# Will this change to a Trainium2 kernel pass its check?

The kernel runs 3 model parts in a row (loftr, citri, dsdec) on the 8 cores of one Trainium2 chip. It is written with Tile and Bass and kept as a source tree under src/, which a build step joins into one file. The check builds it, runs it in the instruction-level simulator with the race detector on, and compares the outputs with a reference. The source before the change passes.

## The change

~~~diff
--- a/src/common/arena.py
+++ b/src/common/arena.py
@@ -33,7 +33,7 @@
 ACT3 = [
     ("x3f", [128, 8, 48], F32), ("x3", [128, 8, 48], BF), ("x3q", [128, 8, 48], BF), ("xg", [128, 16, 48], BF), ("r3", [128, 48], F32), ("r3c", [48, 1], F32),
     ("qn", [128, 2, 48], BF), ("qr", [64, 2, 48], BF), ("qs", [128, 8, 10, 6], BF), ("qall", [128, 8, 10, 6], BF), ("qpad", [128, 5, 6, 32], BF),
-    ("kvs", [48, 72], BF), ("kvall", [6, 8, 72], BF), ("latn", [6, 576], BF), ("lsq", [6, 4], F32), ("lat0", [128, 6, 512], BF), ("krt", [64, 6], BF),
+    ("kvs", [48, 72], BF), ("kvall", [6, 8, 72], BF), ("latn", [6, 576], BF), ("lsq", [6, 4], F32), ("latz", [128, 6, 512], BF), ("krt", [64, 6], BF),
     ("P", [96, 2, 513], BF), ("smx", [96, 2, 8], F32), ("PT", [128, 2, 5, 96], BF), ("ctxT", [128, 4, 96], BF),
     ("y2T", [128, 16, 48], BF), ("y2r", [48, 2048], BF), ("rotT", [64, 6, 513], BF),
 ]
@@ -47,10 +47,10 @@
 W1B = [("wdown", [128, 16, 1024], BF)]
 W1C = [("wgate", [128, 16, 384], BF), ("wupg", [128, 16, 384], BF)]
 W2 = [("wup", [128, 8, 2048], BF)]
-W2B = [("wuv", [128, 4, 2048], BF), ("wo3", [128, 16, 256], BF), ("hidall", [128, 8, 144], BF), ("fall", [128, 8, 96], BF)]
+W2B = [*((f"wuv{b}", [128, 2048], BF) for b in range(4)), ("wo3", [128, 16, 256], BF), ("hidall", [128, 8, 144], BF), ("fall", [128, 8, 96], BF)]
 DIAG = [("diag", [128, 8, 11, 128], BF)]
 DIAGB = [("latT", [128, 6, 4, 513], BF)]
-OWN = [("wq3", [128, 16, 384], BF), ("wsq", [128, 8, 128], BF), ("wex", [128, 1024], BF), ("lat", [128, 6, 4, 512], BF), ("rot", [128, 6, 4, 64], BF),
+OWN = [("wq3", [128, 16, 384], BF), ("wsq", [128, 8, 128], BF), ("wex", [128, 1024], BF), *((f"lat{b}", [128, 4, 512], BF) for b in range(6)), ("rot", [128, 6, 4, 64], BF),
        ("wkv", [128, 16, 72], BF), ("wuk", [128, 4, 2, 128], BF), ("wukT", [128, 2, 512], BF)]
 LATE = [("wdown3", [128, 24, 256], BF)]
 def plan():
@@ -82,6 +82,7 @@
         self.slab = nc.alloc_sbuf_tensor("slab", [128, (END - BASE) // 2 - 64], BF)
         for name, (offset, shape, dtype) in spots.items():
             setattr(self, name, nc.alloc_sbuf_tensor_at(name, shape, dtype, offset=offset))
+        self.lat, self.wuv = [getattr(self, f"lat{b}") for b in range(6)], [getattr(self, f"wuv{b}") for b in range(4)]
         self.bank = [nc.alloc_psum_tensor(f"bank{i}", [128, 512], F32) for i in range(BANKS)]
     def pick(self, names, banks):
         return [getattr(self, n)[:] for n in names.split()] + [self.bank[int(b)][:] for b in banks]
--- a/src/common/kernel.py
+++ b/src/common/kernel.py
@@ -10,6 +10,7 @@
         self.a = Arena(tc.nc)
         self.pe, self.act, self.dve, self.pool = (tc.alloc_semaphore(f"at_{n}") for n in Counts._fields)
         self.ring = [tc.alloc_semaphore(f"ring{i}") for i in range(RING)]
+        self.go = tc.alloc_semaphore("go")
         self.small = [tc.alloc_semaphore(f"small{i}") for i in range(13)]
         self.fin = [tc.alloc_semaphore(f"fin{i}") for i in range(9)]
         self.far = [tc.alloc_semaphore(f"far{i}", fresh=True) for i in range(3)]
--- a/src/common/stream.py
+++ b/src/common/stream.py
@@ -9,6 +9,7 @@
         sp.dma_start(out=out, in_=src).then_inc(k.ring[i % RING], 16)
 def wait(engine, k, i):
     engine.wait_ge(k.ring[i % RING], 16 * (i // RING + 1))
-def behind(k, source):
-    k.nc.sync.clobber_nop([k.nc.sync.lower_ap(source[:])])
+def behind(k, i):
+    k.nc.gpsimd.nop().then_inc(k.go, 1)
+    k.nc.sync.wait_ge(k.go, i)
 
--- a/src/dsdec/attend.py
+++ b/src/dsdec/attend.py
@@ -43,7 +43,7 @@
                 b, cols = 3 * t + i, slice(c * 128, c * 128 + 128)
                 out = a.f32(c // 2)[:, (c % 2) * 96 + b * 16:(c % 2) * 96 + b * 16 + 16]
                 for j in range(5):
-                    rows = a.lat[:, b, j, cols] if j < 4 else a.lat0[:, b, cols]
+                    rows = a.lat[b][:, j, cols] if j < 4 else a.latz[:, b, cols]
                     ins = nc.tensor.matmul(out, rows, a.PT[:, t, j, 32 * i:32 * i + 16], start=j == 0, stop=j == 4)
             if t and c % 2:
                 ins.then_inc(k.pe, 1)
@@ -59,7 +59,7 @@
     nc.tensor.wait_ge(k.dve, n.dve)
     for h in range(16):
         for c in range(4):
-            ins = nc.tensor.matmul(a.f32(2)[:, h * 6:h * 6 + 6], a.wuv[:, c, h * 128:h * 128 + 128], a.ctxT[:, c, h:96:16], start=c == 0, stop=c == 3)
+            ins = nc.tensor.matmul(a.f32(2)[:, h * 6:h * 6 + 6], a.wuv[c][:, h * 128:h * 128 + 128], a.ctxT[:, c, h:96:16], start=c == 0, stop=c == 3)
     ins.then_inc(k.pe, 1)
     nc.vector.wait_ge(k.pe, n.pe + 1)
     nc.vector.tensor_copy(a.mixs[:].rearrange("p h b -> p (h b)"), a.f32(2)[:, 0:96]).then_inc(mark, 1)
--- a/src/dsdec/cache.py
+++ b/src/dsdec/cache.py
@@ -23,7 +23,7 @@
             for c in range(2):
                 for j in range(4):
                     at = 128 * (2 * h + c)
-                    ins = nc.tensor.transpose(bank[:, c * 512 + j * 128:c * 512 + j * 128 + 128], a.lat[:, b, j, at:at + 128], a.ident[:])
+                    ins = nc.tensor.transpose(bank[:, c * 512 + j * 128:c * 512 + j * 128 + 128], a.lat[b][:, j, at:at + 128], a.ident[:])
             ins.then_inc(k.pe, 1)
             engine, copy, sem = ((nc.scalar, nc.scalar.copy, k.act), (nc.vector, nc.vector.tensor_copy, k.dve))[h]
             engine.wait_ge(k.pe, n.pe + 2 * i + h + 1)
--- a/src/dsdec/latent.py
+++ b/src/dsdec/latent.py
@@ -11,7 +11,7 @@
     nc.vector.wait_ge(k.act, n.act + 3)
     nc.vector.scalar_tensor_tensor(a.latn[:, 0:512], kv[:, 0:512], a.lsq[:, 2:3], a.gc[:], OP.mult, OP.mult).then_inc(k.dve, 1)
     nc.scalar.wait_ge(k.dve, n.dve + 1)
-    nc.scalar.dma_start(out=a.lat0[0:1], in_=a.latn[:, 0:512]).then_inc(sent, 16)
+    nc.scalar.dma_start(out=a.latz[0:1], in_=a.latn[:, 0:512]).then_inc(sent, 16)
     nc.tensor.transpose(a.bf(0)[0:64, 24:30], kv[:, 512:576], a.ident[0:6, 0:6])
     nc.tensor.wait_ge(k.dve, n.dve + 1)
     for c in range(4):
--- a/src/dsdec/load.py
+++ b/src/dsdec/load.py
@@ -27,7 +27,7 @@
     return n._replace(dve=n.dve + 3, pool=n.pool + 3)
 def blank(k, n):
     a = k.a
-    for t in (a.qs[:], a.qpad[:], a.lat0[:], a.PT[:, :, 4, :]):
+    for t in (a.qs[:], a.qpad[:], a.latz[:], a.PT[:, :, 4, :]):
         k.nc.gpsimd.memset(t, 0.0).then_inc(k.pool, 1)
     return n._replace(pool=n.pool + 4)
 def pads(k, n):
@@ -35,11 +35,11 @@
         k.nc.gpsimd.memset(t[:, :, 352:384], 0.0).then_inc(k.pool, 1)
     return n._replace(pool=n.pool + 2)
 def cache(k, b):
-    return k.a.lat[:, b], k.ins["dsdec_lat_past"][b].rearrange("(p j) c -> p j c", p=128), ()
+    return k.a.lat[b][:], k.ins["dsdec_lat_past"][b].rearrange("(p j) c -> p j c", p=128), ()
 def columns_of(k, tile, name):
     return tile[:, :, 0:352], k.ins["dsdec_w_" + name].rearrange("(b p) c -> p b c", p=128), ()
 def values(k, b):
-    return k.a.wuv[:, b, :], k.ins["dsdec_w_uv"].rearrange("(b p) h e -> p b (h e)", p=128)[:, b], ()
+    return k.a.wuv[b][:], k.ins["dsdec_w_uv"].rearrange("(b p) h e -> p b (h e)", p=128)[:, b], ()
 def second(k):
     a, ins = k.a, k.ins
     return [(a.wq3[:], ins["dsdec_w_q"].rearrange("(b p) c -> p b c", p=128), ()), (a.wuk[:], ins["dsdec_w_uk"].rearrange("(b p) h e -> p b h e", p=128), ()),
--- a/src/schedule.py
+++ b/src/schedule.py
@@ -40,7 +40,7 @@
 def second(k, n):
     a = k.a
     with section(k, 1, "01234567", "ident e0 ones5 ones10 eps edge sall sn sd qT neg mixT x brow wo x1b mu1 c1 c1q rs2 h2 gb1 vc1 vc2 diag wmup hid1 wmdown wup "
-                 "wdown wsq wex y0c y0o y0r vr3 vc3 csb cs turn ub mu2 c2 c2q rs3 h3 gb2 hid2 yT ysum ysb wq3 wkv wuk wukT lat latT qs qpad lat0 PT ssend",
+                 "wdown wsq wex y0c y0o y0r vr3 vc3 csb cs turn ub mu2 c2 c2q rs3 h3 gb2 hid2 yT ysum ysb wq3 wkv wuk wukT lat0 lat1 lat2 latT qs qpad latz PT",
                  (1, 3, a.e2s[:])):
         n = load3.columns(k, n)
         n = mlp.bias(k, n)
@@ -53,7 +53,7 @@
         n = u = mlp.up(k, n)
         n = load3.turn(k, n)
         n = mlp.down(k, n)
-        stream.behind(k, a.ssend)
+        stream.behind(k, 1)
         stream.run(k, load.WMUP, load.weights(k, "w_mup", "w_mdown"))
         stream.run(k, load2.WUP, load2.second(k, (q.pe, o.pe, u.pe, n.pe)))
         n = conv.edges(k, n)
@@ -74,14 +74,14 @@
     return n
 def third(k, n):
     a = k.a
-    with section(k, 2, "01234567", "ident ones5 eps e2r sq sqb vc2 gl wex x3f x3 yT y0o y1T y1r x3q xg vc3 r3 r3c ones10 wq3 wkv qn qr turn wukT lat rot latT rotT "
-                 "wgate wupg wuv e2s", (2, 1, a.kvs[:]), (3, 2, a.qs[:])):
+    with section(k, 2, "01234567", "ident ones5 eps e2r sq sqb vc2 gl wex x3f x3 yT y0o y1T y1r x3q xg vc3 r3 r3c ones10 wq3 wkv qn qr turn wukT rot latT rotT "
+                 "wgate wupg lat3 lat4 lat5 wuv0 wuv1 wuv2", (2, 1, a.kvs[:]), (3, 2, a.qs[:])):
         n = gate.excite(k, n)
         consts.warm(k, 0, 16)
         n = gate.forward(k, n)
         n = query3.norm(k, n)
         n = load3.pads(k, n)
-        stream.behind(k, a.e2s)
+        stream.behind(k, 2)
         stream.run(k, load3.LAT + 3, load3.third(k))
         n = q = query3.project(k, n, k.mark[2])
         n = query3.absorb(k, n, k.mark[3])
@@ -92,11 +92,11 @@
         close(k, n, k.fin[2])
     return n
 def fourth(k, n):
-    with section(k, 3, "01234567", "ident eps qall qpad kvall latn lsq gc krt turn latT rotT lat0 P smx PT lat ctxT wuv wo3 wgate wupg fall y1r qs",
+    with section(k, 3, "01234567", "ident eps qall qpad kvall latn lsq gc krt turn latT rotT latz P smx PT lat0 lat1 lat2 lat3 lat4 lat5 ctxT wuv0 wuv1 wuv2 wuv3 wo3 wgate wupg fall y1r",
                  (4, 1, k.a.mixs[:]), (8, 1, k.y0[:, :]), rows=k.y1):
         n = final.blank(k, n)
         n = p = attend.pack(k, n)
-        stream.behind(k, k.a.qs)
+        stream.behind(k, 3)
         stream.run(k, load3.WUV + 3, load3.fourth(k))
         out2.send(k, k.y1[:, :], (), k.far[1], k.sent[1], k.own[1])
         exchange.landed(k, k.y0, k.far[0], 3, (k.own[0], 48), k.mark[8])
@@ -139,8 +139,8 @@
         exchange.landed(k, k.y1, k.far[1], 2, (k.own[1], 32), k.mark[9])
         close(k, n, k.fin[4])
     ffn3.gather_o(k)
-    with section(k, 5, "235", "oall x3 xn xnq vc3 xg2 ones11 eps r4 wgate wupg wdown3 gt ut tt os", (6, 1, k.a.hid3[:])):
-        stream.behind(k, k.a.os)
+    with section(k, 5, "235", "oall x3 xn xnq vc3 xg2 ones11 eps r4 wgate wupg wdown3 gt ut tt", (6, 1, k.a.hid3[:])):
+        stream.behind(k, 4)
         stream.run(k, load3.WDOWN, load3.sixth(k))
         n = ffn3.norm(k, n)
         n = ffn3.gate(k, n, k.mark[6])
~~~

## Review

The change splits lat and wuv into per-index tensors, renames lat0 to latz, and replaces clobber_nop in stream.behind with a counting semaphore go. What does src/common/stream.py do in run, wait and behind?

~~~text
$ cat -n src/common/stream.py | sed -n '1,20p'
1	from src.common.kernel import RING
2	def run(k, first, loads):
3	    sp = k.nc.sync
4	    for i, (out, src, credits) in enumerate(loads, first):
5	        if i >= RING:
6	            sp.wait_ge(k.ring[i % RING], 16 * (i // RING))
7	        for sem, value in credits:
8	            sp.wait_ge(sem, value)
9	        sp.dma_start(out=out, in_=src).then_inc(k.ring[i % RING], 16)
10	def wait(engine, k, i):
11	    engine.wait_ge(k.ring[i % RING], 16 * (i // RING + 1))
12	def behind(k, source):
13	    k.nc.sync.clobber_nop([k.nc.sync.lower_ap(source[:])])
~~~

stream.py lines 2 to 13 show run issuing each load on nc.sync after its credits and, from index RING on, a ring wait, and behind placing a clobber nop on the sync engine; what depends on it was not shown there. How does src/schedule.py place sections, loads, behind and close?

~~~text
$ cat -n src/schedule.py | sed -n '1,75p'
1	from src.citri import conv, ffn, gate
2	from src.citri import load as load2
3	from src.citri import norm as norm2
4	from src.citri import out as out2
5	from src.common import consts, exchange, softmax, stream
6	from src.common.kernel import CLOSERS, START, close
7	from src.dsdec import attend, cache, final, latent
8	from src.dsdec import ffn as ffn3
9	from src.dsdec import load as load3
10	from src.dsdec import query as query3
11	from src.dsdec.config import SCALE
12	from src.loftr import kv, load, mlp, norm, oproj, out, query, state
13	def section(k, i, banks, names, *ready, rows=None):
14	    done = {(k.fin[i], CLOSERS): k.a.pick(names, banks) + ([rows[:, :]] if rows else [])} | {(k.mark[m], value): [tensor] for m, value, tensor in ready}
15	    return k.tc.tile_critical(name=f"section{i}", done=done)
16	def first(k):
17	    with section(k, 0, "01234567", "ident ones5 ones10 ones11 e0 eps edge x vr1 vr1b brow vc1 xh st1 mv1 rs1 hT neg ek kk vv qT sn sd wk wv wq wo "
18	                 "vr2 vr2b vc2 gl vr3 gc csb", (0, 4, k.a.ssend[:])):
19	        load.start(k)
20	        n = consts.fixed(k, START)
21	        k.nc.tensor.wait_ge(k.dve, 1)
22	        consts.warm(k, 3, 60)
23	        n = h = norm.first(k, n)
24	        n = p = kv.project(k, n, 0, h)
25	        n = h = norm.second(k, n)
26	        n = kv.counts(k, n)
27	        n = kv.activate(k, n, 0, p.pe)
28	        n = p = kv.project(k, n, 1, h)
29	        n = kv.activate(k, n, 1, p.pe)
30	        n = kv.state(k, n, k.mark[0])
31	        n = query.project(k, n)
32	        n = load2.taps(k, n)
33	        n = load2.columns(k, n)
34	        n = load.columns(k, n)
35	        n = consts.means(k, n)
36	        n = state.blank(k, n)
37	        consts.warm(k, 3, 24)
38	        close(k, n, k.fin[0])
39	    return n
40	def second(k, n):
41	    a = k.a
42	    with section(k, 1, "01234567", "ident e0 ones5 ones10 eps edge sall sn sd qT neg mixT x brow wo x1b mu1 c1 c1q rs2 h2 gb1 vc1 vc2 diag wmup hid1 wmdown wup "
43	                 "wdown wsq wex y0c y0o y0r vr3 vc3 csb cs turn ub mu2 c2 c2q rs3 h3 gb2 hid2 yT ysum ysb wq3 wkv wuk wukT lat latT qs qpad lat0 PT ssend",
44	                 (1, 3, a.e2s[:])):
45	        n = load3.columns(k, n)
46	        n = mlp.bias(k, n)
47	        n = norm2.bias(k, n)
48	        n = conv.diagonals(k, n, range(8))
49	        n = state.total(k, n)
50	        n = q = query.mix(k, n)
51	        n = o = oproj.run(k, n)
52	        n = mlp.norm(k, n)
53	        n = u = mlp.up(k, n)
54	        n = load3.turn(k, n)
55	        n = mlp.down(k, n)
56	        stream.behind(k, a.ssend)
57	        stream.run(k, load.WMUP, load.weights(k, "w_mup", "w_mdown"))
58	        stream.run(k, load2.WUP, load2.second(k, (q.pe, o.pe, u.pe, n.pe)))
59	        n = conv.edges(k, n)
60	        load3.latent(k)
61	        n = c = conv.run(k, n)
62	        n = r = out.turn(k, n)
63	        n = load3.blank(k, n)
64	        n = norm2.run(k, n, c.pe)
65	        n = ffn.up(k, n)
66	        stream.run(k, load3.WQ, load3.second(k))
67	        n = out.copy(k, n, r.pe)
68	        n = ffn.down(k, n)
69	        n = gate.squeeze(k, n, k.mark[1])
70	        n = cache.keys(k, n)
71	        n = cache.latents(k, n, 0, ((3, 5, 7), (4, 6, 1)), ((k.act, n.act), (k.dve, n.dve)))
72	        consts.warm(k, 0, 20)
73	        close(k, n, k.fin[1])
74	    return n
75	def third(k, n):
~~~

What do the later sections of src/schedule.py, from the third to the last, list as tiles and how do they order loads and waits?

~~~text
$ cat -n src/schedule.py | sed -n '75,154p'
75	def third(k, n):
76	    a = k.a
77	    with section(k, 2, "01234567", "ident ones5 eps e2r sq sqb vc2 gl wex x3f x3 yT y0o y1T y1r x3q xg vc3 r3 r3c ones10 wq3 wkv qn qr turn wukT lat rot latT rotT "
78	                 "wgate wupg wuv e2s", (2, 1, a.kvs[:]), (3, 2, a.qs[:])):
79	        n = gate.excite(k, n)
80	        consts.warm(k, 0, 16)
81	        n = gate.forward(k, n)
82	        n = query3.norm(k, n)
83	        n = load3.pads(k, n)
84	        stream.behind(k, a.e2s)
85	        stream.run(k, load3.LAT + 3, load3.third(k))
86	        n = q = query3.project(k, n, k.mark[2])
87	        n = query3.absorb(k, n, k.mark[3])
88	        n = o = out2.own(k, n)
89	        n = cache.latents(k, n, 3, ((2, 3, 4), (5, 6, 0)), ((k.act, q.act), (k.dve, q.dve), (k.mark[2], 1), (k.mark[3], 2)))
90	        n = cache.rotary(k, n, (7, 3, 5))
91	        n = out2.turn(k, n, o.dve)
92	        close(k, n, k.fin[2])
93	    return n
94	def fourth(k, n):
95	    with section(k, 3, "01234567", "ident eps qall qpad kvall latn lsq gc krt turn latT rotT lat0 P smx PT lat ctxT wuv wo3 wgate wupg fall y1r qs",
96	                 (4, 1, k.a.mixs[:]), (8, 1, k.y0[:, :]), rows=k.y1):
97	        n = final.blank(k, n)
98	        n = p = attend.pack(k, n)
99	        stream.behind(k, k.a.qs)
100	        stream.run(k, load3.WUV + 3, load3.fourth(k))
101	        out2.send(k, k.y1[:, :], (), k.far[1], k.sent[1], k.own[1])
102	        exchange.landed(k, k.y0, k.far[0], 3, (k.own[0], 48), k.mark[8])
103	        k.nc.tensor.wait_ge(k.act, p.act)
104	        k.nc.tensor.wait_ge(k.dve, p.dve)
105	        n = a = attend.scores(k, n, 0, 1)
106	        n = b = attend.scores(k, n, 1, 1)
107	        n = latent.run(k, n, k.small[10])
108	        k.nc.tensor.wait_ge(k.dve, n.dve)
109	        n = c = attend.scores(k, n, 0, 0)
110	        n = d = attend.scores(k, n, 1, 0)
111	        shifted = []
112	        for t, counts in enumerate(((a.pe, c.pe), (b.pe, d.pe))):
113	            n = softmax.shift(k, n, attend.spans(k, t), k.a.smx[:, t, :], SCALE, counts)
114	            shifted.append(n.dve)
115	        for t in range(2):
116	            n = w = attend.weights(k, n, t, shifted[t])
117	            n = e = softmax.divide(k, n, k.a.P[:, t, :], k.a.smx[:, t, :], w.act)
118	            n = attend.turn(k, n, t, e.dve)
119	        n = attend.context(k, n, k.small[10])
120	        n = attend.mix(k, n, k.mark[4])
121	        close(k, n, k.fin[3])
122	    return n
123	def run(k):
124	    n = first(k)
125	    state.gather(k)
126	    n = second(k, n)
127	    gate.gather(k)
128	    k.tc.no_sync_barrier()
129	    with k.tc.tile_critical(name="rows", done={(k.mark[10], 1): [k.y0[:, :], k.a.y0r[:]]}):
130	        out.send(k, k.y0[:, :], (), k.far[0], k.sent[0], k.own[0])
131	        k.nc.gpsimd.nop().then_inc(k.mark[10], 1)
132	    n = third(k, n)
133	    query3.scatter(k)
134	    n = fourth(k, n)
135	    sent = ffn3.gather_mix(k)
136	    exchange.store(k, k.y0, k.outs[0], sent)
137	    with section(k, 4, "4", "wo3 mixall", (5, 1, k.a.os[:]), (9, 1, k.y1[:, :])):
138	        n = ffn3.oproj(k, n, k.mark[5])
139	        exchange.landed(k, k.y1, k.far[1], 2, (k.own[1], 32), k.mark[9])
140	        close(k, n, k.fin[4])
141	    ffn3.gather_o(k)
142	    with section(k, 5, "235", "oall x3 xn xnq vc3 xg2 ones11 eps r4 wgate wupg wdown3 gt ut tt os", (6, 1, k.a.hid3[:])):
143	        stream.behind(k, k.a.os)
144	        stream.run(k, load3.WDOWN, load3.sixth(k))
145	        n = ffn3.norm(k, n)
146	        n = ffn3.gate(k, n, k.mark[6])
147	        close(k, n, k.fin[5])
148	    sent = ffn3.gather_hidden(k)
149	    exchange.store(k, k.y1, k.outs[1], sent)
150	    with section(k, 6, "014", "hidall wdown3 fall fs xn y2T y2r ident"):
151	        n = d = ffn3.down(k, n)
152	        final.send(k, d)
153	        n = final.total(k, n)
154	        close(k, n, k.fin[6])
~~~

schedule.py lines 56 to 143 show behind placed between earlier work and loads in sections 1, 2, 3 and 5; the changed lists drop ssend, e2s, qs and os. Hazards: early loads over live bytes, tensor slots reused, go counts, and pool order. Where does src/common/arena.py place each tensor, and which share bytes?

~~~text
$ cat -n src/common/arena.py | sed -n '1,80p'
1	from src.common.ops import BF, F32
2	BASE, END = 16640, 229344
3	BANKS = 8
4	def lay(base, *items):
5	    out = {}
6	    for name, shape, dtype in items:
7	        size = 4 if dtype == F32 else 2
8	        for n in shape[1:]:
9	            size *= n
10	        out[name] = (base, shape, dtype)
11	        base += -(-size // 32) * 32
12	    return out, base
13	CONST = [
14	    ("ident", [128, 128], BF), ("ones5", [128, 128], BF), ("ones10", [128, 128], BF), ("ones11", [128, 128], BF),
15	    ("e0", [128, 182], BF), ("edge", [128, 4], F32), ("eps", [128, 2], F32), ("brow", [128, 4, 512], BF),
16	    ("vr1", [8, 128], BF), ("vr1b", [20, 128], BF), ("vc1", [128, 28], F32), ("vr2", [88, 128], BF), ("vr2b", [57, 128], BF), ("vc2", [128, 145], F32),
17	    ("vr3", [32, 128], BF), ("vc3", [128, 32], F32), ("turn", [64, 64], BF), ("gc", [6, 512], BF), ("cs", [64, 2], F32), ("csb", [64, 2], BF),
18	]
19	ACT1 = [
20	    ("x", [128, 2, 512], BF), ("xh", [128, 2, 512], BF), ("st1", [128, 2, 6], F32), ("mv1", [128, 2, 2], F32), ("rs1", [128, 2], F32),
21	    ("hT", [128, 4, 182], BF), ("neg", [128, 2, 512], F32), ("ek", [128, 2, 512], BF), ("kk", [128, 2, 512], BF), ("vv", [128, 2, 4, 129], BF),
22	    ("ssend", [128, 4, 65], BF), ("sall", [128, 8, 260], BF), ("sn", [128, 4, 128], BF), ("sd", [128, 4, 128], BF),
23	    ("qT", [128, 4, 182], BF), ("mixT", [128, 4, 182], BF), ("x1b", [128, 4, 182], BF), ("c1", [128, 4, 182], BF), ("c1q", [128, 4, 182], BF),
24	    ("mu1", [128, 182], F32), ("rs2", [128, 182], F32), ("h2", [128, 4, 183], BF), ("gb1", [128, 8], F32), ("hid1", [128, 8, 182], BF),
25	]
26	KEEP = [("y0c", [128, 4, 182], BF), ("y0o", [128, 4, 160], BF), ("y0r", [128, 2, 512], BF)]
27	ACT2 = [
28	    ("ub", [128, 8, 128], BF), ("c2", [128, 8, 128], BF), ("c2q", [128, 8, 128], BF), ("mu2", [128, 128], F32), ("rs3", [128, 128], F32), ("h3", [128, 8, 129], BF), ("gb2", [128, 16], F32),
29	    ("hid2", [128, 16, 128], BF), ("yT", [128, 8, 128], BF), ("ysum", [128, 8], F32), ("ysb", [128, 8], BF),
30	    ("e2s", [128, 73], BF), ("e2r", [128, 8, 73], BF), ("sq", [128, 4], F32), ("sqb", [128, 1], BF), ("gl", [128, 3, 8], F32),
31	    ("y1T", [128, 8, 128], BF), ("y1r", [128, 1024], BF),
32	]
33	ACT3 = [
34	    ("x3f", [128, 8, 48], F32), ("x3", [128, 8, 48], BF), ("x3q", [128, 8, 48], BF), ("xg", [128, 16, 48], BF), ("r3", [128, 48], F32), ("r3c", [48, 1], F32),
35	    ("qn", [128, 2, 48], BF), ("qr", [64, 2, 48], BF), ("qs", [128, 8, 10, 6], BF), ("qall", [128, 8, 10, 6], BF), ("qpad", [128, 5, 6, 32], BF),
36	    ("kvs", [48, 72], BF), ("kvall", [6, 8, 72], BF), ("latn", [6, 576], BF), ("lsq", [6, 4], F32), ("lat0", [128, 6, 512], BF), ("krt", [64, 6], BF),
37	    ("P", [96, 2, 513], BF), ("smx", [96, 2, 8], F32), ("PT", [128, 2, 5, 96], BF), ("ctxT", [128, 4, 96], BF),
38	    ("y2T", [128, 16, 48], BF), ("y2r", [48, 2048], BF), ("rotT", [64, 6, 513], BF),
39	]
40	ACT3B = [
41	    ("mixs", [128, 16, 6], BF), ("mixall", [128, 8, 96], BF), ("os", [128, 2, 48], BF), ("oall", [128, 8, 96], BF),
42	    ("xn", [128, 16, 48], F32), ("xnq", [128, 16, 48], BF), ("xg2", [128, 16, 48], BF), ("r4", [128, 48], F32),
43	    ("gt", [128, 3, 48], F32), ("tt", [128, 3, 48], F32), ("ut", [128, 3, 48], F32), ("hid3", [128, 3, 48], BF), ("fs", [128, 96], BF),
44	]
45	W1 = [("wk", [128, 4, 512], BF), ("wv", [128, 4, 512], BF), ("wq", [128, 4, 512], BF), ("wo", [128, 4, 512], BF),
46	      ("wmup", [128, 4, 1024], BF), ("wmdown", [128, 8, 512], BF)]
47	W1B = [("wdown", [128, 16, 1024], BF)]
48	W1C = [("wgate", [128, 16, 384], BF), ("wupg", [128, 16, 384], BF)]
49	W2 = [("wup", [128, 8, 2048], BF)]
50	W2B = [("wuv", [128, 4, 2048], BF), ("wo3", [128, 16, 256], BF), ("hidall", [128, 8, 144], BF), ("fall", [128, 8, 96], BF)]
51	DIAG = [("diag", [128, 8, 11, 128], BF)]
52	DIAGB = [("latT", [128, 6, 4, 513], BF)]
53	OWN = [("wq3", [128, 16, 384], BF), ("wsq", [128, 8, 128], BF), ("wex", [128, 1024], BF), ("lat", [128, 6, 4, 512], BF), ("rot", [128, 6, 4, 64], BF),
54	       ("wkv", [128, 16, 72], BF), ("wuk", [128, 4, 2, 128], BF), ("wukT", [128, 2, 512], BF)]
55	LATE = [("wdown3", [128, 24, 256], BF)]
56	def plan():
57	    spots, marks = {}, {}
58	    def put(mark, base, items, room=None):
59	        got, end = lay(base, *items)
60	        assert room is None or end <= base + room, (mark, end - base, room)
61	        spots.update(got)
62	        marks[mark] = end
63	        return end
64	    a = put("const", BASE, CONST)
65	    b = max(put("act1", a, ACT1), put("act3", a, ACT3))
66	    c = put("keep", b, KEEP)
67	    d = put("act2", c, ACT2)
68	    put("act3b", c, ACT3B, 12832)
69	    e = put("w1", d, W1)
70	    put("w1b", d, W1B, e - d)
71	    put("w1c", d, W1C, e - d)
72	    f = put("w2", e, W2)
73	    put("w2b", e, W2B, f - e)
74	    g = max(put("diag", f, DIAG), put("diagb", f, DIAGB))
75	    put("own", g, OWN)
76	    put("late", g, LATE, 12288)
77	    return spots, marks
78	class Arena:
79	    def __init__(self, nc):
80	        spots, marks = plan()
~~~

schedule.py lines 57, 58, 66, 85, 100 and 144 name load functions of the load modules. Which tensors do src/dsdec/load.py's lists fill, in which order, and with which credits?

~~~text
$ cat -n src/dsdec/load.py | sed -n '1,80p'
1	from src.common import consts
2	from src.common.ops import OP
3	WQ, WUK, LAT, ROT, WUV, WO, WGATE, WUP, WDOWN = 14, 15, 16, 22, 23, 27, 28, 29, 30
4	def vectors(k):
5	    a, ins, sp = k.a, k.ins, k.nc.sync
6	    consts.rows(sp, k.small[3], a.vr3, [ins["dsdec_g_a"], ins["dsdec_g_m"]])
7	    sp.dma_start(out=a.gc[:], in_=ins["dsdec_g_c"].rearrange("(o c) -> o c", o=1).broadcast_to([6, 512])).then_inc(k.small[3], 16)
8	    for i, name in enumerate(("dsdec_cos", "dsdec_sin")):
9	        for h in range(2):
10	            sp.dma_start(out=a.csb[32 * h:32 * h + 32, i:i + 1], in_=ins[name].rearrange("o c -> c o")).then_inc(k.small[3], 16)
11	def columns(k, n):
12	    k.nc.tensor.wait_ge(k.small[3], 112)
13	    return consts.turn(k, n, k.a.vr3, 32, 7, k.a.vc3[:])
14	def turn(k, n):
15	    nc, a = k.nc, k.a
16	    nc.gpsimd.memset(a.turn[:], 0.0).then_inc(k.pool, 1)
17	    for i, (base, fill) in enumerate(((-32, 1.0), (32, -1.0))):
18	        nc.gpsimd.wait_ge(k.pool, n.pool + i + 1)
19	        nc.gpsimd.affine_select(out=a.turn[:], in_=a.turn[:], compare_op=OP.not_equal, fill=fill, base=base, pattern=[[1, 64]], channel_multiplier=-1).then_inc(k.pool, 1)
20	    nc.vector.wait_ge(k.small[3], 112)
21	    nc.vector.tensor_copy(a.cs[:], a.csb[:]).then_inc(k.dve, 1)
22	    nc.vector.wait_ge(k.dve, n.dve + 1)
23	    nc.vector.wait_ge(k.pool, n.pool + 3)
24	    nc.vector.tensor_scalar(a.turn[:], a.turn[:], a.cs[:, 1:2], None, OP.mult).then_inc(k.dve, 1)
25	    nc.vector.wait_ge(k.dve, n.dve + 2)
26	    nc.vector.scalar_tensor_tensor(a.turn[:], a.ident[0:64, 0:64], a.cs[:, 0:1], a.turn[:], OP.mult, OP.add).then_inc(k.dve, 1)
27	    return n._replace(dve=n.dve + 3, pool=n.pool + 3)
28	def blank(k, n):
29	    a = k.a
30	    for t in (a.qs[:], a.qpad[:], a.lat0[:], a.PT[:, :, 4, :]):
31	        k.nc.gpsimd.memset(t, 0.0).then_inc(k.pool, 1)
32	    return n._replace(pool=n.pool + 4)
33	def pads(k, n):
34	    for t in (k.a.wgate, k.a.wupg):
35	        k.nc.gpsimd.memset(t[:, :, 352:384], 0.0).then_inc(k.pool, 1)
36	    return n._replace(pool=n.pool + 2)
37	def cache(k, b):
38	    return k.a.lat[:, b], k.ins["dsdec_lat_past"][b].rearrange("(p j) c -> p j c", p=128), ()
39	def columns_of(k, tile, name):
40	    return tile[:, :, 0:352], k.ins["dsdec_w_" + name].rearrange("(b p) c -> p b c", p=128), ()
41	def values(k, b):
42	    return k.a.wuv[:, b, :], k.ins["dsdec_w_uv"].rearrange("(b p) h e -> p b (h e)", p=128)[:, b], ()
43	def second(k):
44	    a, ins = k.a, k.ins
45	    return [(a.wq3[:], ins["dsdec_w_q"].rearrange("(b p) c -> p b c", p=128), ()), (a.wuk[:], ins["dsdec_w_uk"].rearrange("(b p) h e -> p b h e", p=128), ()),
46	            *(cache(k, b) for b in range(3))]
47	def latent(k):
48	    k.nc.scalar.dma_start(out=k.a.wkv[:], in_=k.ins["dsdec_w_kv"].rearrange("(b p) c -> p b c", p=128)).then_inc(k.small[12], 16)
49	def third(k):
50	    rot = k.ins["dsdec_rot_past"].rearrange("b (p j) c -> p b j c", p=128)
51	    return [*(cache(k, b) for b in range(3, 6)), (k.a.rot[:], rot, ()), *(values(k, b) for b in range(3))]
52	def fourth(k):
53	    return [values(k, 3), (k.a.wo3[:], k.ins["dsdec_w_o"].rearrange("(b p) c -> p b c", p=128), ()), columns_of(k, k.a.wgate, "gate"), columns_of(k, k.a.wupg, "up")]
54	def sixth(k):
55	    w = k.ins["dsdec_w_down"].rearrange("(r i) c -> i r c", r=8)
56	    t = k.a.wdown3[:].rearrange("p (r o) c -> p r o c", o=3)
57	    return [*((t[:, :, o, :], w[128 * o:128 * o + 128], ()) for o in range(2)), (t[0:96, :, 2, :], w[256:352], ())]
~~~

load.py lines 37 to 53 and schedule.py lines 66, 85 and 100 show cache 0 to 2 loaded in section 1, 3 to 5 in section 2, values 0 to 2 in section 2, value 3 in section 3; arena.py lines 49, 50, 72 and 73 show wuv starting where wup does. schedule.py lines 13 to 15 show done mapping a final semaphore and CLOSERS to the picked tensors; its effect was not shown. What do docs/ pages say about tile_critical, done, entry waits and clobber_nop?

~~~text
$ grep -rnE 'tile_critical|clobber_nop|done=' docs
(library or docs, not printed)
~~~

The docs grep pointed to the section on critical sections in 02-tile.md, with hits from line 118 to line 180. Which rules there cover a left-out tensor and a per-engine entry wait?

~~~text
$ cat -n docs/trainium-docs/programming-models/02-tile.md | sed -n '116,188p'
(library or docs, not printed)
~~~

The docs section on critical sections in 02-tile.md says that, with done=, Tile has each instruction of a body wait for what was done before the section to the tensors that it uses, and that it puts no waits between the instructions of a body. What waits and work over src/ run on gpsimd ahead of each of the four new nops?

~~~text
$ grep -rnE 'gpsimd|pool\.|k\.pool|n\.pool' src
src/citri/gate.py:7:    nc.gpsimd.wait_ge(k.pool, n.pool)
src/citri/gate.py:8:    nc.gpsimd.tensor_copy(a.e2s[:, 48:72].rearrange("p (b c) -> p b c", b=4), a.y0o[:, :, NEXT]).then_inc(mark, 1)
src/citri/gate.py:9:    nc.gpsimd.wait_ge(k.act, n.act)
src/citri/gate.py:10:    nc.gpsimd.tensor_copy(a.e2s[:, 0:48].rearrange("p (b c) -> p b c", b=8), a.yT[:, :, NEXT]).then_inc(mark, 1)
src/citri/conv.py:7:        k.nc.gpsimd.affine_select(out=k.a.diag[:, b], in_=spread(taps, 2, 128), compare_op=OP.is_equal, fill=0.0, base=0,
src/citri/conv.py:8:                                  pattern=[[0, TAPS], [-1, 128]], channel_multiplier=1).then_inc(k.pool, 1)
src/citri/conv.py:9:    return n._replace(pool=n.pool + len(blocks))
src/citri/conv.py:12:    for engine, sem, first, m, e in ((nc.vector, k.dve, 128, 5, 2), (nc.gpsimd, k.pool, 122, 6, 3)):
src/citri/conv.py:18:        nc.gpsimd.tensor_copy(a.y0o[:, :, at:at + m], a.y0c[:, :, first:first + m]).then_inc(k.pool, 1)
src/citri/conv.py:20:    return n._replace(dve=n.dve + 1, pool=n.pool + 4)
src/citri/conv.py:25:    nc.tensor.wait_ge(k.pool, n.pool - 3)
src/schedule.py:131:        k.nc.gpsimd.nop().then_inc(k.mark[10], 1)
src/common/consts.py:12:    nc.gpsimd.memset(a.ident[:], 0.0).then_inc(k.pool, 1)
src/common/consts.py:13:    nc.gpsimd.wait_ge(k.pool, n.pool + 1)
src/common/consts.py:14:    nc.gpsimd.affine_select(out=a.ident[:], in_=a.ident[:], compare_op=OP.not_equal, fill=1.0, base=0, pattern=[[-1, 128]], channel_multiplier=1).then_inc(k.pool, 1)
src/common/consts.py:15:    return n._replace(dve=n.dve + 6, pool=n.pool + 2)
src/common/exchange.py:36:    pool = k.nc.gpsimd
src/common/exchange.py:37:    for arm in pool.switch_core_id(n=CHIP_ARMS):
src/common/exchange.py:41:                pool.wait_ge(sem, value)
src/common/exchange.py:43:                pool.remote_dma(dst, src, remote_sem=far, local_sem=sent, **target(arm, 0))
src/common/exchange.py:44:            pool.nop().then_inc(far, arrivals(len(places[rank])))
src/common/exchange.py:46:                pool.wait_ge(sem, engines(arm) * count)
src/common/kernel.py:23:    for engine, sem, count in ((nc.tensor, k.pe, n.pe), (nc.scalar, k.act, n.act), (nc.vector, k.dve, n.dve), (nc.gpsimd, k.pool, n.pool)):
src/loftr/norm.py:39:    nc.tensor.wait_ge(k.pool, 2)
src/loftr/state.py:4:    k.nc.gpsimd.memset(k.a.sn[:], 0.0).then_inc(k.pool, 1)
src/loftr/state.py:5:    k.nc.gpsimd.memset(k.a.sd[:], 0.0).then_inc(k.pool, 1)
src/loftr/state.py:6:    return n._replace(pool=n.pool + 2)
src/loftr/out.py:5:    nc.tensor.wait_ge(k.pool, n.pool)
src/dsdec/final.py:4:    k.nc.gpsimd.memset(k.a.fall[:], 0.0).then_inc(k.pool, 1)
src/dsdec/final.py:5:    return n._replace(pool=n.pool + 1)
src/dsdec/load.py:16:    nc.gpsimd.memset(a.turn[:], 0.0).then_inc(k.pool, 1)
src/dsdec/load.py:18:        nc.gpsimd.wait_ge(k.pool, n.pool + i + 1)
src/dsdec/load.py:19:        nc.gpsimd.affine_select(out=a.turn[:], in_=a.turn[:], compare_op=OP.not_equal, fill=fill, base=base, pattern=[[1, 64]], channel_multiplier=-1).then_inc(k.pool, 1)
src/dsdec/load.py:23:    nc.vector.wait_ge(k.pool, n.pool + 3)
src/dsdec/load.py:27:    return n._replace(dve=n.dve + 3, pool=n.pool + 3)
src/dsdec/load.py:31:        k.nc.gpsimd.memset(t, 0.0).then_inc(k.pool, 1)
src/dsdec/load.py:32:    return n._replace(pool=n.pool + 4)
src/dsdec/load.py:35:        k.nc.gpsimd.memset(t[:, :, 352:384], 0.0).then_inc(k.pool, 1)
src/dsdec/load.py:36:    return n._replace(pool=n.pool + 2)
~~~

The grep for gpsimd over src/ lists no gpsimd line in mlp, query, oproj or softmax files; Pool work ahead of one or more of the new nops is in conv, load, final, gate, exchange, consts, state, kernel and schedule. Line 160 of 02-tile.md says that, where done= omits a tensor placed with alloc_sbuf_tensor_at, the drains stay, with a warning. Do the bodies still access ssend, e2s, qs, os, or whole lists of tensors by other names, and where do the gathers read them?

~~~text
$ grep -rnE '\.(ssend|e2s|qs|os)\b|a\.(lat|wuv)|getattr|def (gather|scatter|send)' src
src/citri/gate.py:8:    nc.gpsimd.tensor_copy(a.e2s[:, 48:72].rearrange("p (b c) -> p b c", b=4), a.y0o[:, :, NEXT]).then_inc(mark, 1)
src/citri/gate.py:10:    nc.gpsimd.tensor_copy(a.e2s[:, 0:48].rearrange("p (b c) -> p b c", b=8), a.yT[:, :, NEXT]).then_inc(mark, 1)
src/citri/gate.py:20:    nc.vector.tensor_copy(a.e2s[:, 72:73], out).then_inc(mark, 1)
src/citri/gate.py:22:def gather(k):
src/citri/gate.py:23:    exchange.broadcast(k.tc, (k.a.e2r[:], k.a.e2s[:], exchange.GATHER))
src/citri/out.py:17:def send(k, every, ready, far, sent, own):
src/schedule.py:18:                 "vr2 vr2b vc2 gl vr3 gc csb", (0, 4, k.a.ssend[:])):
src/schedule.py:44:                 (1, 3, a.e2s[:])):
src/schedule.py:56:        stream.behind(k, a.ssend)
src/schedule.py:78:                 "wgate wupg wuv e2s", (2, 1, a.kvs[:]), (3, 2, a.qs[:])):
src/schedule.py:84:        stream.behind(k, a.e2s)
src/schedule.py:99:        stream.behind(k, k.a.qs)
src/schedule.py:137:    with section(k, 4, "4", "wo3 mixall", (5, 1, k.a.os[:]), (9, 1, k.y1[:, :])):
src/schedule.py:143:        stream.behind(k, k.a.os)
src/common/arena.py:87:        return [getattr(self, n)[:] for n in names.split()] + [self.bank[int(b)][:] for b in banks]
src/loftr/kv.py:51:        nc.scalar.activation(out=a.ssend[0:64, 2 * h:2 * h + 2, :], in_=p[0:64, :, 0:65], func=AF.Copy).then_inc(mark, 1)
src/loftr/kv.py:53:        nc.vector.tensor_copy(a.ssend[64:128, 2 * h:2 * h + 2, :], p[64:128, :, 64:129]).then_inc(mark, 1)
src/loftr/state.py:7:def gather(k):
src/loftr/state.py:8:    exchange.broadcast(k.tc, (k.a.sall[:], k.a.ssend[:].rearrange("p g c -> p (g c)"), exchange.GATHER))
src/loftr/out.py:16:def send(k, every, ready, far, sent, own):
src/build.py:6:module's names by string (globals(), getattr on a module), assignments to another module's names.
src/build.py:52:            if ours and (n not in self.tree.body or getattr(n, "level", 0)):
src/build.py:85:        at = f"{path_of(self.name)}:{getattr(n, 'lineno', 0)}"
src/build.py:116:            outer = [*a.defaults, *filter(None, a.kw_defaults), *getattr(n, "decorator_list", ())]
src/build.py:117:            outer += [x for x in (*(y.annotation for y in args), getattr(n, "returns", None)) if x]
src/dsdec/latent.py:6:    nc.scalar.activation(out=a.latn[:, 0:512], in_=kv[:, 0:512], func=AF.Square, accum_out=a.lsq[:, 0:1]).then_inc(k.act, 1)
src/dsdec/latent.py:12:    nc.vector.scalar_tensor_tensor(a.latn[:, 0:512], kv[:, 0:512], a.lsq[:, 2:3], a.gc[:], OP.mult, OP.mult).then_inc(k.dve, 1)
src/dsdec/latent.py:14:    nc.scalar.dma_start(out=a.lat0[0:1], in_=a.latn[:, 0:512]).then_inc(sent, 16)
src/dsdec/latent.py:18:        ins = nc.tensor.transpose(a.bf(0)[:, c * 6:c * 6 + 6], a.latn[:, c * 128:c * 128 + 128], a.ident[0:6, 0:6])
src/dsdec/latent.py:24:    nc.vector.tensor_copy(a.latT[:, :, :, NEW], a.bf(0)[:, 0:24].rearrange("p (c b) -> p b c", c=4)).then_inc(k.dve, 1)
src/dsdec/query.py:60:    qs = a.qs[:].rearrange("p s i b -> p i s b")
src/dsdec/query.py:65:def scatter(k):
src/dsdec/query.py:67:                       (k.a.qall[:].rearrange("p r i b -> p r (i b)"), k.a.qs[:].rearrange("p s i b -> p (s i b)"), dict(rearrange="R p (S f) -> S p R f")))
src/dsdec/final.py:6:def send(k, n):
src/dsdec/ffn.py:5:def gather_mix(k):
src/dsdec/ffn.py:15:    nc.vector.tensor_copy(a.os[:].rearrange("p i t -> p (i t)"), a.f32(4)[:, 0:96]).then_inc(mark, 1)
src/dsdec/ffn.py:17:def gather_o(k):
src/dsdec/ffn.py:18:    exchange.broadcast(k.tc, (k.a.oall[:], k.a.os[:].rearrange("p i t -> p (i t)"), exchange.GATHER))
src/dsdec/ffn.py:63:def gather_hidden(k):
src/dsdec/cache.py:26:                    ins = nc.tensor.transpose(bank[:, c * 512 + j * 128:c * 512 + j * 128 + 128], a.lat[:, b, j, at:at + 128], a.ident[:])
(47 lines in all)
~~~

Which batches does each cache.latents step in src/dsdec/cache.py read?

~~~text
$ cat -n src/dsdec/cache.py | sed -n '1,55p'
1	from src.common import stream
2	from src.dsdec.load import LAT, ROT, WUK
3	def keys(k, n):
4	    nc, a = k.nc, k.a
5	    stream.wait(nc.tensor, k, WUK)
6	    for h in range(2):
7	        for c in range(4):
8	            ins = nc.tensor.transpose(a.bf(2)[:, h * 512 + c * 128:h * 512 + c * 128 + 128], a.wuk[:, c, h, :], a.ident[:])
9	    ins.then_inc(k.pe, 1)
10	    nc.vector.wait_ge(k.pe, n.pe + 1)
11	    nc.vector.tensor_copy(a.wukT[:].rearrange("p h c -> p (h c)"), a.bf(2)).then_inc(k.dve, 1)
12	    return n._replace(pe=n.pe + 1, dve=n.dve + 1)
13	def latents(k, n, first, banks, free):
14	    nc, a = k.nc, k.a
15	    for sem, value in free:
16	        nc.tensor.wait_ge(sem, value)
17	    for i in range(3):
18	        b = first + i
19	        for h in range(2):
20	            bank = a.bf(banks[h][i])
21	            if h == 0:
22	                stream.wait(nc.tensor, k, LAT + b)
23	            for c in range(2):
24	                for j in range(4):
25	                    at = 128 * (2 * h + c)
26	                    ins = nc.tensor.transpose(bank[:, c * 512 + j * 128:c * 512 + j * 128 + 128], a.lat[:, b, j, at:at + 128], a.ident[:])
27	            ins.then_inc(k.pe, 1)
28	            engine, copy, sem = ((nc.scalar, nc.scalar.copy, k.act), (nc.vector, nc.vector.tensor_copy, k.dve))[h]
29	            engine.wait_ge(k.pe, n.pe + 2 * i + h + 1)
30	            src = bank.rearrange("p (c s) -> p c s", c=2)
31	            for s, at in ((0, 0), (1, 257)):
32	                copy(a.latT[:, b, 2 * h:2 * h + 2, at:at + 256], src[:, :, s * 256:s * 256 + 256]).then_inc(sem, 1)
33	    return n._replace(pe=n.pe + 6, act=n.act + 6, dve=n.dve + 6)
34	def rotary(k, n, banks):
35	    nc, a = k.nc, k.a
36	    stream.wait(nc.tensor, k, ROT)
37	    nc.tensor.wait_ge(k.act, n.act)
38	    nc.tensor.wait_ge(k.dve, n.dve)
39	    for i in range(3):
40	        bank = a.bf(banks[i])
41	        for b in range(2):
42	            for j in range(4):
43	                at = b * 512 + j * 128
44	                ins = nc.tensor.transpose(bank[0:64, at:at + 128], a.rot[:, 2 * i + b, j, :], a.ident[:])
45	        ins.then_inc(k.pe, 1)
46	        nc.vector.wait_ge(k.pe, n.pe + i + 1)
47	        src = bank[0:64, :].rearrange("p (b s) -> p b s", b=2)
48	        for s, at in ((0, 0), (1, 257)):
49	            nc.vector.tensor_copy(a.rotT[:, 2 * i:2 * i + 2, at:at + 256], src[:, :, s * 256:s * 256 + 256]).then_inc(k.dve, 1)
50	    return n._replace(pe=n.pe + 3, dve=n.dve + 6)
~~~

How do pack, context and mix in src/dsdec/attend.py order the reads of lat and wuv behind the loads?

~~~text
$ cat -n src/dsdec/attend.py | sed -n '1,68p'
1	from src.common import softmax, stream
2	from src.dsdec.config import NEW, PAST, SCALE, SPANS
3	from src.dsdec.load import WUV
4	BANKS = ((4, 5), (6, 7))
5	def pack(k, n):
6	    for h, (copy, sem) in enumerate(((k.nc.vector.tensor_copy, k.dve), (k.nc.scalar.copy, k.act))):
7	        src = k.a.qall[:].rearrange("p r (c h) b -> p h c b r", h=2)[:, h]
8	        copy(k.a.qpad[:].rearrange("p c b (r h) -> p h c b r", h=2)[:, h, :, :, 0:8], src).then_inc(sem, 1)
9	    return n._replace(act=n.act + 1, dve=n.dve + 1)
10	def spans(k, t):
11	    return [k.a.f32(BANKS[t][s])[0:96, 0:SPANS[s][1]] for s in (1, 0)]
12	def scores(k, n, t, s):
13	    nc, a = k.nc, k.a
14	    at, m = SPANS[s]
15	    for c in range(5):
16	        for i in range(3):
17	            b, p = 3 * t + i, 128 if c < 4 else 64
18	            keys = a.latT[:, b, c, at:at + m] if c < 4 else a.rotT[:, b, at:at + m]
19	            ins = nc.tensor.matmul(a.f32(BANKS[t][s])[32 * i:32 * i + 32, 0:m], a.qpad[0:p, c, b, :], keys, start=c == 0, stop=c == 4)
20	    ins.then_inc(k.pe, 1)
21	    return n._replace(pe=n.pe + 1)
22	def weights(k, n, t, dve):
23	    return softmax.powers(k, n, spans(k, t), [k.a.P[:, t, at:at + m] for at, m in SPANS[::-1]], k.a.smx[:, t, :], SCALE, dve)
24	def turn(k, n, t, dve):
25	    nc, a = k.nc, k.a
26	    bank = a.bf(2 + t)
27	    nc.tensor.wait_ge(k.dve, dve)
28	    for j, at in enumerate(PAST):
29	        nc.tensor.transpose(bank[:, j * 96:j * 96 + 96], a.P[:, t, at:at + 128], a.ident[0:96, 0:96])
30	    nc.tensor.transpose(bank[0:1, 384:480], a.P[:, t, NEW:NEW + 1], a.ident[0:96, 0:96]).then_inc(k.pe, 1)
31	    engine, copy, sem = ((nc.vector, nc.vector.tensor_copy, k.dve), (nc.scalar, nc.scalar.copy, k.act))[t]
32	    engine.wait_ge(k.pe, n.pe + 1)
33	    copy(a.PT[:, t, 0:4, :].rearrange("p j c -> p (j c)"), bank[:, 0:384]).then_inc(sem, 1)
34	    copy(a.PT[0:1, t, 4, :], bank[0:1, 384:480]).then_inc(sem, 1)
35	    return n._replace(pe=n.pe + 1, **({"act": n.act + 2} if t else {"dve": n.dve + 2}))
36	def context(k, n, new):
37	    nc, a = k.nc, k.a
38	    nc.tensor.wait_ge(new, 16)
39	    for t in range(2):
40	        nc.tensor.wait_ge(k.act if t else k.dve, n.act if t else n.dve)
41	        for c in range(4):
42	            for i in range(3):
43	                b, cols = 3 * t + i, slice(c * 128, c * 128 + 128)
44	                out = a.f32(c // 2)[:, (c % 2) * 96 + b * 16:(c % 2) * 96 + b * 16 + 16]
45	                for j in range(5):
46	                    rows = a.lat[:, b, j, cols] if j < 4 else a.lat0[:, b, cols]
47	                    ins = nc.tensor.matmul(out, rows, a.PT[:, t, j, 32 * i:32 * i + 16], start=j == 0, stop=j == 4)
48	            if t and c % 2:
49	                ins.then_inc(k.pe, 1)
50	    for h, (engine, copy, sem) in enumerate(((nc.scalar, nc.scalar.copy, k.act), (nc.vector, nc.vector.tensor_copy, k.dve))):
51	        engine.wait_ge(k.pe, n.pe + h + 1)
52	        copy(a.ctxT[:, 2 * h:2 * h + 2, :].rearrange("p c n -> p (c n)"), a.f32(h)[:, 0:192]).then_inc(sem, 1)
53	    return n._replace(pe=n.pe + 2, act=n.act + 1, dve=n.dve + 1)
54	def mix(k, n, mark):
55	    nc, a = k.nc, k.a
56	    for b in range(4):
57	        stream.wait(nc.tensor, k, WUV + b)
58	    nc.tensor.wait_ge(k.act, n.act)
59	    nc.tensor.wait_ge(k.dve, n.dve)
60	    for h in range(16):
61	        for c in range(4):
62	            ins = nc.tensor.matmul(a.f32(2)[:, h * 6:h * 6 + 6], a.wuv[:, c, h * 128:h * 128 + 128], a.ctxT[:, c, h:96:16], start=c == 0, stop=c == 3)
63	    ins.then_inc(k.pe, 1)
64	    nc.vector.wait_ge(k.pe, n.pe + 1)
65	    nc.vector.tensor_copy(a.mixs[:].rearrange("p h b -> p (h b)"), a.f32(2)[:, 0:96]).then_inc(mark, 1)
66	    return n._replace(pe=n.pe + 1)
~~~

latz follows lsq in the third activation list of arena.py, and the sums there place it over ssend. Does the changed kernel pass the check?

## Verdict

1. The change splits lat and wuv by index, renames lat0 to latz, and replaces the sync clobber with Pool nops counted by go. Sizes are equal: 6*4*512*2 = 24576 bytes for lat and 4*2048*2 = 16384 for wuv, so offsets stay.
2. Deadlock: sync now waits for Pool. The gpsimd grep shows consts, state, diagonals and turn ahead of the first nop, with waits on k.pool alone; ahead of later nops it also shows conv.py lines 12 to 18, blank, pads and gate.py line 9, which waits on k.act. None of these needs a later load. Closed.
3. Count: Pool alone increments go, in order, to 4; sync waits for 1 to 4. Closed.
4. Early loads: plan() puts no other tensor on the bytes of lat3 to lat5. wuv shares bytes with wup, listed at fin[1]; with done=, Tile orders accesses at section edges also between tensors that alloc_sbuf_tensor_at put on common bytes under unlike names (02-tile.md 153 and 154). wgate still follows pads. PE waits for each ring value in latents and mix. A ring increment may run ahead of a PE wait, but stream.py line 6 first awaits the earlier value. Closed.
5. Weightiest: the clobber of ssend is gone, and latz (20480 to 26624 past BASE) covers ssend (24896 to 25440). The memset of latz in section 1 gets its own Tile wait for the gather's read, as an alias. Closed by the same rule.
6. Dropped e2s, qs and os have no other access in those sections.

Forecast: passes.

## The check

~~~text
tile_stack_loftr_citri_dsdec.py: 34 modules, 1424 lines
Relative error of output 0 in the simulator: 2.718e-03
Relative error of output 1 in the simulator: 3.209e-03
Relative error of output 2 in the simulator: 4.538e-03
1 passed
~~~

## What the pass rests on

The changed kernel passed. Its safety likely rests most on each Pool nop standing ahead of Pool work that needs the loads held back by go; conv.edges waits on act and dve counts. Do up and down in src/loftr/mlp.py reach those counts only behind PE waits for the WMUP and WMDOWN loads?

~~~text
$ cat -n src/loftr/mlp.py | sed -n '20,75p'
20	    n = norms.deviation(k, n, a.ones5[:], 0, NP, [(a.c1q[:, b, :], n.act - 1 + b // 2) for b in range(4)], a.eps[:, 0:1], a.rs2[:])
21	    consts.warm(k, 1, 16)
22	    return norms.scale(k, n, a.c1, a.rs2[:], a.h2, NP, a.vc1[:, VEC["g_m"]:VEC["g_m"] + 4])
23	def bias(k, n):
24	    k.nc.vector.wait_ge(k.act, n.act)
25	    k.nc.vector.tensor_copy(k.a.h2[:, :, NP:NP + 1], k.a.vc1[:, VEC["b_m"]:VEC["b_m"] + 4].unsqueeze(2)).then_inc(k.dve, 1)
26	    return n._replace(dve=n.dve + 1)
27	def up(k, n):
28	    nc, a = k.nc, k.a
29	    stream.wait(nc.tensor, k, WMUP)
30	    for o in range(8):
31	        out = a.f32(1 + o % 4)
32	        if o >= 4:
33	            nc.tensor.wait_ge(k.act, n.act + o - 3)
34	        for i in range(4):
35	            if o == 0:
36	                nc.tensor.wait_ge(k.dve, n.dve - 3 + i)
37	            ins = nc.tensor.matmul(out[:, 0:NP + 1], a.wmup[:, i, o * 128:o * 128 + 128], a.h2[:, i, :], start=i == 0, stop=i == 3)
38	        ins.then_inc(k.pe, 1)
39	        at = VEC["b_mup"] + o
40	        nc.vector.wait_ge(k.pe, n.pe + o + 1)
41	        nc.vector.tensor_tensor(a.gb1[:, o:o + 1], out[:, NP:NP + 1], a.vc1[:, at:at + 1], OP.add).then_inc(k.dve, 1)
42	        nc.scalar.wait_ge(k.dve, n.dve + o + 1)
43	        nc.scalar.activation(out=a.hid1[:, o, :], in_=out[:, 0:NP], func=AF.Gelu_apprx_tanh, bias=a.gb1[:, o:o + 1]).then_inc(k.act, 1)
44	    return n._replace(pe=n.pe + 8, act=n.act + 8, dve=n.dve + 8)
45	def down(k, n):
46	    nc, a = k.nc, k.a
47	    stream.wait(nc.tensor, k, WMDOWN)
48	    nc.scalar.preload_act_table_set("natural_log_exp_and_others")
49	    for o in range(4):
50	        at = (o % 2) * NP
51	        out = a.f32(5 + o // 2)[:, at:at + NP]
52	        for i in range(8):
53	            if o == 0:
54	                nc.tensor.wait_ge(k.act, n.act - 7 + i)
55	            ins = nc.tensor.matmul(out, a.wmdown[:, i, o * 128:o * 128 + 128], a.hid1[:, i, :], start=False, stop=i == 7, skip_group_check=True)
56	        if o % 2:
57	            ins.then_inc(k.pe, 1)
58	    nc.vector.wait_ge(k.pe, n.pe + 1)
59	    nc.scalar.wait_ge(k.pe, n.pe + 2)
60	    for o in range(4):
61	        src = a.f32(5 + o // 2)[:, (o % 2) * NP:(o % 2) * NP + NP]
62	        bias = a.vc1[:, VEC["b_mdown"] + o:VEC["b_mdown"] + o + 1]
63	        if o < 2:
64	            nc.vector.tensor_scalar(a.y0c[:, o, :], src, bias, None, OP.add).then_inc(k.dve, 1)
65	        else:
66	            nc.scalar.activation(out=a.y0c[:, o, :], in_=src, func=AF.Identity, bias=bias).then_inc(k.act, 1)
67	    return n._replace(pe=n.pe + 2, act=n.act + 2, dve=n.dve + 2)
~~~

mlp.py lines 29 and 47 are PE waits for the WMUP and WMDOWN loads. How do lines 50 to 62 of src/schedule.py, now with the change, place behind, the two stream.run lines and conv.edges?

~~~text
$ cat -n src/schedule.py | sed -n '50,62p'
50	        n = q = query.mix(k, n)
51	        n = o = oproj.run(k, n)
52	        n = mlp.norm(k, n)
53	        n = u = mlp.up(k, n)
54	        n = load3.turn(k, n)
55	        n = mlp.down(k, n)
56	        stream.behind(k, 1)
57	        stream.run(k, load.WMUP, load.weights(k, "w_mup", "w_mdown"))
58	        stream.run(k, load2.WUP, load2.second(k, (q.pe, o.pe, u.pe, n.pe)))
59	        n = conv.edges(k, n)
60	        load3.latent(k)
61	        n = c = conv.run(k, n)
62	        n = r = out.turn(k, n)
~~~

mlp.py lines 29, 47 and 58 to 66 put the act and dve counts that conv.edges awaits behind the WMUP and WMDOWN loads; schedule.py lines 56 to 59 have behind ahead of both. Does the kernel stop when the first Pool nop moves behind conv.edges and the sync wait stays?

The change rests on the order on Pool: the nop that raises go must stand ahead of Pool work that needs the loads held back on sync. In section 1, conv.edges makes Pool wait for the act and dve counts of mlp.down, whose PE matmuls follow the waits for WMUP and WMDOWN. With the nop behind conv.edges, sync waits for go, Pool for mlp.down, PE for WMUP, and the WMUP load stands behind sync's wait. That circle should never open, so the run should end in a deadlock.

~~~diff
--- a/src/schedule.py
+++ b/src/schedule.py
@@ -53,10 +53,11 @@
         n = u = mlp.up(k, n)
         n = load3.turn(k, n)
         n = mlp.down(k, n)
-        stream.behind(k, 1)
+        k.nc.sync.wait_ge(k.go, 1)
         stream.run(k, load.WMUP, load.weights(k, "w_mup", "w_mdown"))
         stream.run(k, load2.WUP, load2.second(k, (q.pe, o.pe, u.pe, n.pe)))
         n = conv.edges(k, n)
+        k.nc.gpsimd.nop().then_inc(k.go, 1)
         load3.latent(k)
         n = c = conv.run(k, n)
         n = r = out.turn(k, n)
~~~

A deadlock, likely of the run in the simulator: sync waits for go at 1, PE for the ring semaphore of WMUP, and Pool for at_act or at_dve; no output is compared.

~~~text
tile_stack_loftr_citri_dsdec.py: 34 modules, 1425 lines
E   concourse.bass_interp.DeadlockException: Deadlock detected!
Core 2 deadlocked waiting for Sem113 (go), sem=0 is_ge 1 in I-888
Core 2 deadlocked waiting for Sem102 (at_act), sem=34 is_ge 44 in I-914
Core 2 deadlocked waiting for Sem107 (ring2), sem=0 is_ge 16 in I-751
Core 2 deadlocked waiting for Sem103 (at_dve), sem=41 is_ge 42 in I-762
Core 2 deadlocked waiting for Sem101 (at_pe), sem=24 is_ge 25 in I-760
(cores stuck: [0, 1, 2, 3, 4, 5, 6, 7]; every core's waits and its program are in check.log)
1 failed
~~~

## Why

In src/schedule.py, section 1, `stream.behind(k, 1)` puts a nop on Pool that raises `go`, and a wait for `go` on sync ahead of the WMUP and WMDOWN loads. The nop stands before `conv.edges`, where Pool waits for act and dve counts that `mlp.down` reaches after PE has waited for those loads. The changed kernel passed. With the nop moved behind `conv.edges`, all eight cores deadlocked in the run; core 2's waits included `go` and `ring2`, both at 0, and `at_act` at 34 of 44. The runs do not isolate the split of `lat` and `wuv`, the bytes shared by `latz` and `ssend`, or the later nops. In these runs the kernel passed where what held loads back on sync did not need those loads, and deadlocked where it did.

Read before the verdict: src/common/stream.py:1-20, src/schedule.py:1-75, src/schedule.py:75-154, src/common/arena.py:1-80, src/dsdec/load.py:1-80, docs/trainium-docs/programming-models/02-tile.md:116-188, src/dsdec/cache.py:1-55, src/dsdec/attend.py:1-68.
